# Will this change to a Trainium2 kernel pass its check?

The kernel runs 3 model parts in a row (gemma1b, dsv2, olmo1) on the 8 cores of one Trainium2 chip. It is written with Tile and Bass and kept as a source tree under src/, which a build step joins into one file. The check builds it, runs it in the instruction-level simulator with the race detector on, and compares the outputs with a reference. The source before the change passes.

## The change

~~~diff
--- a/src/common/stream.py
+++ b/src/common/stream.py
@@ -5,13 +5,19 @@
     def __init__(self, k, depth=16):
         self.k, self.depth, self.count = k, depth, 0
         self.ring = [k.tc.alloc_semaphore(f"stream{i}") for i in range(depth)]
-    def load(self, out, in_, after=(), run=None):
+        self.issued = []
+    def load(self, out, in_, after=(), run=None, ahead=None):
         sp = self.k.sp
         sp.wait(after)
         turn, slot = divmod(self.count, self.depth)
         self.count += 1
         if turn:
             sp.wait(Mark(self.ring[slot], 16 * turn))
+        if ahead:
+            sp.wait(self.issued[-ahead])
         sp.eng.dma_start(out=out, in_=in_, **({"max_dma_last_dim": run} if run else {})).then_inc(self.ring[slot], 16)
-        return Mark(self.ring[slot], 16 * (turn + 1))
+        self.issued.append(Mark(self.ring[slot], 16 * (turn + 1)))
+        return self.issued[-1]
+    def pieces(self, pairs, after=(), run=None, ahead=None):
+        return [self.load(out, in_, after, run, ahead) for out, in_ in pairs]
 
--- a/src/dsv2/inputs.py
+++ b/src/dsv2/inputs.py
@@ -12,13 +12,15 @@
     kv, raw = tiles(k.ins["dsv2_w_kv"], 0, 16), k.sb["d_wkv_raw"]
     k.m["d_wkv_raw"] = [k.stream.load(raw[:, :, 0:128], kv[:, :, bass.ds((k.sp_pid // 2) * 128, 128)], after),
                         k.stream.load(raw[:, :, 128:192], kv[:, :, 512:576])]
-def load_tiles(k, name, k0, k1, after=()):
+def load_tiles(k, name, k0, k1, after=(), ahead=None):
     out = {"w_q": "d_wq_raw", "w_lift": "d_lift", "w_o": "d_wo"}[name]
-    k.m.setdefault(("loaded", out), []).append(k.stream.load(k.sb[out][:, k0:k1, :], tiles(k.ins[f"dsv2_{name}"], k0, k1), after))
-def load_up(k, name, k0, after=()):
-    k1 = k0 + 4
-    out = k.sb[f"d_{name}"][:, FF * k0 : FF * k1].rearrange("p (k c) -> p k c", c=FF)
-    k.m.setdefault(f"d_{name}", []).append(k.stream.load(out, tiles(k.ins[f"dsv2_w_{name}"], k0, k1), after))
+    step = 4 if ahead else k1 - k0
+    pairs = [(k.sb[out][:, i : i + step, :], tiles(k.ins[f"dsv2_{name}"], i, i + step)) for i in range(k0, k1, step)]
+    k.m.setdefault(("loaded", out), []).append(k.stream.pieces(pairs, after, ahead=ahead))
+def load_up(k, name, after=(), ahead=None):
+    out = k.sb[f"d_{name}"][:, 0 : 16 * FF].rearrange("p (k c) -> p k c", c=FF)
+    src = tiles(k.ins[f"dsv2_w_{name}"], 0, 16)
+    k.m[f"d_{name}"] = k.stream.pieces([(out[:, i, :], src[:, i, :]) for i in range(16)], after, ahead=ahead)
 def pad(k, after):
     k.pool.wait(after)
     for name in ("d_gate", "d_up"):
@@ -27,9 +29,11 @@
     for rows in (slice(32, 64), slice(64, 128)):
         k.pool.wait(k.pool.last)
         k.m["d_down zeros"] = k.pool.done(k.nc.gpsimd.memset(k.sb["d_down"][rows, 5, :], 0.0))
-def load_down(k, hidden, after):
-    for j in hidden:
+def load_down(k, after, ahead=None):
+    pairs = []
+    for j in range(6):
         rows = 128 if j < 5 else HIDDEN[5][1]
-        src = k.ins["dsv2_w_down"][128 * j : 128 * j + rows, :]
-        k.m.setdefault("d_down", []).append(k.stream.load(k.sb["d_down"][0:rows, j, :], src, [after, k.m["folded"], k.m["d_down zeros"]], run=1024))
+        for cols in (slice(0, 1024), slice(1024, 2048)):
+            pairs.append((k.sb["d_down"][0:rows, j, cols], k.ins["dsv2_w_down"][128 * j : 128 * j + rows, cols]))
+    k.m["d_down"] = k.stream.pieces(pairs, [after, k.m["folded"], k.m["d_down zeros"]], run=1024, ahead=ahead)
 
--- a/src/phases/dsv2.py
+++ b/src/phases/dsv2.py
@@ -15,18 +15,11 @@
     lift.values(k, g, d)
     lift.scale_keys(k, g, 0, a)
     lift.scale_keys(k, g, 1, b)
-def stream_for_mlp(k, part):
-    if part == 0:
-        inputs.load_up(k, "gate", 0, [k.m["y", 0].ready, k.m["x1", 2], k.m["y_attn", 1]])
-        inputs.load_up(k, "gate", 4, k.m["y", 1].ready)
-        inputs.load_up(k, "gate", 8, k.m["yr", 1].ready)
-    elif part == 1:
-        inputs.load_tiles(k, "w_o", 0, 16, k.m["kvT", 0].ready)
-        for name, k0 in (("gate", 12), ("up", 0), ("up", 4), ("up", 8)):
-            inputs.load_up(k, name, k0)
-        inputs.load_up(k, "up", 12, k.m["d_mix", 0])
-    else:
-        inputs.load_down(k, range(6), k.m["xg", 0])
+def stream_for_mlp(k):
+    inputs.load_up(k, "gate", [k.m["x1", 2], k.m["y_attn", 1]], 3)
+    inputs.load_tiles(k, "w_o", 0, 16, ahead=2)
+    inputs.load_up(k, "up", ahead=3)
+    inputs.load_down(k, (), 2)
 def first_half(k):
     project.latents(k, 0, 4)
     late_end(k)
@@ -53,7 +46,6 @@
     attend.scores(k, 1, 0, 4)
     attend.scores(k, 1, 1, 5)
     out.send(k, 0, 2)
-    stream_for_mlp(k, 2)
     finish.spread_rows(k, 1)
     mlp.zero_rows(k)
     attend.softmax(k, 1, (4, 5))
@@ -66,8 +58,7 @@
     attend.mix(k, 1, 0, 0)
     attend.mix(k, 1, 1, 1)
 def dsv2_attention(k):
-    stream_for_mlp(k, 0)
+    stream_for_mlp(k)
     first_half(k)
-    stream_for_mlp(k, 1)
     second_half(k)
 
--- a/src/phases/mlp.py
+++ b/src/phases/mlp.py
@@ -1,4 +1,5 @@
 from src.common import act_tables
+from src.common.warm import warm
 from src.dsv2 import fold
 from src.dsv2 import inputs as d_inputs
 from src.gemma1b import attend, finish, inputs, mlp, out
@@ -45,10 +46,11 @@
         if n > 2:
             fold.fold_tile(k, "wq", n - 3)
     d_inputs.zero_down(k)
-    late(k, 0)
+    warm(k, 6, 6)
     finish.start(k, 0, 7)
     fold.fold_tile(k, "wq", 3)
     finish.end(k, 0, 4)
+    late(k, 0)
     late(k, 1)
     finish.send(k, 0, 5)
     fold.fold_tile(k, "wq", 4)
~~~

## Review

The change moves DMA loads for the dsv2 MLP earlier and drops several waits. How does src/phases/dsv2.py order stream_for_mlp and the halves, and on which marks do the old loads wait?

~~~text
$ cat -n src/phases/dsv2.py | sed -n '1,75p'
1	from src.dsv2 import attend, inputs, lift, mlp, out, project
2	from src.gemma1b import finish
3	from src.gemma1b import mlp as g_mlp
4	from src.phases.mlp import gemma1b_down, late_end
5	def queries(k, g, banks):
6	    for part, bank in zip((2, 0, 1), banks):
7	        project.query_tile(k, g, part, bank)
8	    project.rotate_queries(k, g, banks[0])
9	def lift_half(k, g, banks):
10	    a, b, c, d = banks
11	    lift.latent_squares(k, g)
12	    lift.keys(k, g, 0, a)
13	    lift.keys(k, g, 1, b)
14	    lift.latent_scales(k, g, c)
15	    lift.values(k, g, d)
16	    lift.scale_keys(k, g, 0, a)
17	    lift.scale_keys(k, g, 1, b)
18	def stream_for_mlp(k, part):
19	    if part == 0:
20	        inputs.load_up(k, "gate", 0, [k.m["y", 0].ready, k.m["x1", 2], k.m["y_attn", 1]])
21	        inputs.load_up(k, "gate", 4, k.m["y", 1].ready)
22	        inputs.load_up(k, "gate", 8, k.m["yr", 1].ready)
23	    elif part == 1:
24	        inputs.load_tiles(k, "w_o", 0, 16, k.m["kvT", 0].ready)
25	        for name, k0 in (("gate", 12), ("up", 0), ("up", 4), ("up", 8)):
26	            inputs.load_up(k, name, k0)
27	        inputs.load_up(k, "up", 12, k.m["d_mix", 0])
28	    else:
29	        inputs.load_down(k, range(6), k.m["xg", 0])
30	def first_half(k):
31	    project.latents(k, 0, 4)
32	    late_end(k)
33	    project.rotate_keys(k, 0, 5)
34	    queries(k, 0, (5, 6, 7))
35	    g_mlp.late_product(k, 2)
36	    lift_half(k, 0, (4, 5, 2, 3))
37	    project.latents(k, 1, 0)
38	    attend.scores(k, 0, 0, 6)
39	    attend.scores(k, 0, 1, 7)
40	    attend.softmax(k, 0, (6, 7))
41	    project.rotate_keys(k, 1, 1)
42	    queries(k, 1, (5, 0, 1))
43	    attend.turn_probs(k, 0, 0, 2)
44	    attend.turn_probs(k, 0, 1, 3)
45	    attend.mix(k, 0, 0, 6)
46	    attend.mix(k, 0, 1, 7)
47	    finish.spread_rows(k, 0)
48	def second_half(k):
49	    gemma1b_down(k, 2)
50	    lift_half(k, 1, (4, 5, 0, 1))
51	    out.w_o(k, 0, 3)
52	    out.residual(k, 0, 3)
53	    attend.scores(k, 1, 0, 4)
54	    attend.scores(k, 1, 1, 5)
55	    out.send(k, 0, 2)
56	    stream_for_mlp(k, 2)
57	    finish.spread_rows(k, 1)
58	    mlp.zero_rows(k)
59	    attend.softmax(k, 1, (4, 5))
60	    finish.turn_all_rows(k, 0, (0, 1))
61	    finish.start(k, 2, 6)
62	    finish.turn_all_rows(k, 1, (2, 3))
63	    finish.end(k, 2, 7)
64	    attend.turn_probs(k, 1, 0, 2)
65	    attend.turn_probs(k, 1, 1, 3)
66	    attend.mix(k, 1, 0, 0)
67	    attend.mix(k, 1, 1, 1)
68	def dsv2_attention(k):
69	    stream_for_mlp(k, 0)
70	    first_half(k)
71	    stream_for_mlp(k, 1)
72	    second_half(k)
~~~

The lines showed that the old loads waited on y 0 and 1 ready, yr 1 ready, kvT 0 ready, d_mix 0 and xg 0, and that the new ones keep x1 2 and y_attn 1. Hazards to decide: SBUF overlap of d_gate, d_up, d_wo and d_down with tiles still live, and blocked SP order. Where is the SBUF layout defined?

~~~text
$ grep -rnE 'd_gate|d_up|d_wo\b|d_down|stream_for_mlp|load_up|load_down|load_tiles|"w_o"' src
src/olmo1/inputs.py:14:def load_wo(k, after):
src/gemma1b/inputs.py:37:    k.m["w_o"] = k.stream.load(k.sb["w_o"][:], tiles(k.ins["gemma1b_w_o"], 0, 2))
src/gemma1b/inputs.py:38:def load_up(k, name, part, k0, k1, after=()):
src/gemma1b/inputs.py:42:def load_down(k, k0, k1, after=()):
src/gemma1b/plan.py:7:        ("w_q", [128, 9, 256], BF), ("w_o", [128, 2, 1152], BF),
src/gemma1b/out.py:8:    k.pe.wait(k.m["mixT", a], k.m["w_o"])
src/gemma1b/out.py:14:            t = mm(k, y, sb["mixT"][:, half, 128 * a : 128 * a + n], sb["w_o"][:, half, cols], half == 0, half == 1, mark=half == 1)
src/phases/last.py:43:    inputs.load_wo(k, k.m["d_mix", 1].read)
src/phases/mlp.py:7:    inputs.load_up(k, "w_up", 1, 0, 9, k.m["hT", 0])
src/phases/mlp.py:9:    d_inputs.load_tiles(k, "w_lift", 0, 4)
src/phases/mlp.py:10:    inputs.load_down(k, 0, 3)
src/phases/mlp.py:11:    inputs.load_down(k, 3, 7)
src/phases/mlp.py:12:    d_inputs.load_tiles(k, "w_q", 0, 16, [k.m["head scale", "q", 1], k.m["xo"]])
src/phases/attention.py:26:        inputs.load_up(k, "w_gate", 0, k0, k0 + 3)
src/phases/attention.py:29:        inputs.load_up(k, "w_up", 0, k0, k0 + 3)
src/phases/attention.py:120:    inputs.load_up(k, "w_up", 0, 6, 9, k.m["w parts", 0].ready)
src/phases/attention.py:121:    inputs.load_up(k, "w_gate", 1, 0, 9)
src/phases/dsv2.py:18:def stream_for_mlp(k, part):
src/phases/dsv2.py:20:        inputs.load_up(k, "gate", 0, [k.m["y", 0].ready, k.m["x1", 2], k.m["y_attn", 1]])
src/phases/dsv2.py:21:        inputs.load_up(k, "gate", 4, k.m["y", 1].ready)
src/phases/dsv2.py:22:        inputs.load_up(k, "gate", 8, k.m["yr", 1].ready)
src/phases/dsv2.py:24:        inputs.load_tiles(k, "w_o", 0, 16, k.m["kvT", 0].ready)
src/phases/dsv2.py:26:            inputs.load_up(k, name, k0)
src/phases/dsv2.py:27:        inputs.load_up(k, "up", 12, k.m["d_mix", 0])
src/phases/dsv2.py:29:        inputs.load_down(k, range(6), k.m["xg", 0])
src/phases/dsv2.py:56:    stream_for_mlp(k, 2)
src/phases/dsv2.py:69:    stream_for_mlp(k, 0)
src/phases/dsv2.py:71:    stream_for_mlp(k, 1)
src/dsv2/inputs.py:15:def load_tiles(k, name, k0, k1, after=()):
src/dsv2/inputs.py:16:    out = {"w_q": "d_wq_raw", "w_lift": "d_lift", "w_o": "d_wo"}[name]
src/dsv2/inputs.py:18:def load_up(k, name, k0, after=()):
src/dsv2/inputs.py:24:    for name in ("d_gate", "d_up"):
src/dsv2/inputs.py:29:        k.m["d_down zeros"] = k.pool.done(k.nc.gpsimd.memset(k.sb["d_down"][rows, 5, :], 0.0))
src/dsv2/inputs.py:30:def load_down(k, hidden, after):
src/dsv2/inputs.py:34:        k.m.setdefault("d_down", []).append(k.stream.load(k.sb["d_down"][0:rows, j, :], src, [after, k.m["folded"], k.m["d_down zeros"]], run=1024))
src/dsv2/mlp.py:17:    return [_product(k, g, j, w, bank) for w, bank in zip(("d_gate", "d_up"), banks)]
src/dsv2/mlp.py:40:    k.pe.wait(k.m["d_down"], k.m["d_hid", g], k.banks.free[bank])
src/dsv2/mlp.py:44:            t = mm(k, y[:, s, :], sb["d_down"][:, j, 128 * m : 128 * m + 128], sb[f"d_hid{g}"][:, j, :], j == 0, j == 5, mark=j == 5)
src/dsv2/plan.py:5:    row("C", 0, ("d_wq", [128, 9, 384], BF), ("d_wkv", [128, 9, 192], BF), ("d_lift", [128, 4, 512], BF), ("d_wo", [128, 16, 256], BF),
src/dsv2/plan.py:6:        ("d_down", [128, 6, 2048], BF))
(44 lines in all)
~~~

The grep pointed to src/dsv2/plan.py lines 5 and 6 for d_wo and d_down in row C. At which offsets do those tiles and d_gate and d_up lie?

~~~text
$ cat -n src/dsv2/plan.py | sed -n '1,50p'
1	from src.common.kit import BF, F32
2	from src.dsv2.config import EACH, FF, GROUPS, PAD
3	def place(k):
4	    row = k.sb.row
5	    row("C", 0, ("d_wq", [128, 9, 384], BF), ("d_wkv", [128, 9, 192], BF), ("d_lift", [128, 4, 512], BF), ("d_wo", [128, 16, 256], BF),
6	        ("d_down", [128, 6, 2048], BF))
7	    at = row("C", 24704, ("d_wq_raw", [128, 16, 384], BF), ("d_wkv_raw", [128, 16, 192], BF))
8	    assert at <= k.sb.at["d_down"] + 5 * 4096
9	    row("A", 0, ("d_gate", [128, 16 * FF + PAD], BF), ("d_up", [128, 16 * FF + PAD], BF))
10	    at = row("D", 43712, *((f"yr{h}", [128, 8, 11, 16], BF) for h in (0, 1)),
11	             *((f"kvT{h}", [128, 512], BF) for h in (0, 1)), *((f"kv_src{h}", [128, 64], BF) for h in (0, 1)),
12	             *((f"k_raw{h}", [128, 128], BF) for h in (0, 1)))
13	    at = row("D", at, ("qn", [128, 2, 256], BF), ("q_raw", [128, 256], BF), ("q_rot", [128, 256], BF), ("d_t1", [128, 128], F32),
14	        ("d_t2", [128, 128], F32), ("d_cosT", [128, 256], BF), ("d_sinT", [128, 256], BF), ("d_mix_src", [128, 2, 128], BF),
15	        ("k_rot", [128, 256], BF), ("kn", [128, 2, 256], BF), ("fold", [128, 384], F32))
16	    assert k.sb.at["fold"] == 58304 and at <= 60096
17	    row("D", 56768, ("fold2", [128, 384], F32))
18	    row("D", 60096, ("x2", [128, 2, 256], F32))
19	    row("D", 0, ("lat_sq0", [128, 4, 128], BF), ("lat_r0", [128, 128], F32), ("d_prob0", [128, 2, 128], F32), ("d_probn0", [128, 2, 128], BF),
20	        ("d_probT0", [128, 2, 128], BF), ("d_v", [128, 2, 256], BF), ("d_mix0", [128, 8, 2, 128], BF))
21	    row("D", 8704, ("lat_sq1", [128, 4, 128], BF), ("lat_r1", [128, 128], F32), ("d_probn1", [128, 2, 256], BF), ("d_probT1", [128, 2, 256], BF))
22	    row("D", 13312, ("d_mix1", [128, 8, 2, 128], BF))
23	    row("D", 17408, ("xg1", [128, 8, 258], BF), ("d_prob1", [128, 2, 256], F32))
24	    row("D", 27136, ("xg0", [128, 8, 258], BF), ("xg_src", [128, 2, 258], BF))
25	    row("D", 2560, ("x2_sq", [128, 2, 256], BF))
26	    row("D", 0, ("r2", [128, 256], F32), ("d_a", [128, 6, EACH], BF))
27	    row("D", 3584, ("y1_tok", [128, 2, 256], BF), *((f"d_hid{g}", [128, 6, EACH], BF) for g in range(GROUPS)), ("y1b", [128, 2, 256], BF))
28	    row("D", 8704, *((f"d_y_src{g}", [128, 8, 2, EACH], BF) for g in range(GROUPS)))
29	    for g, place_ in enumerate((21536, 32768)):
30	        row("D", place_, (f"d_y_dst{g}", [128, 8, 2, EACH], BF))
~~~

The grep pointed to src/gemma1b/plan.py line 7 for other tiles. Which tiles of the Gemma part share the same rows and where do they lie?

~~~text
$ cat -n src/gemma1b/plan.py | sed -n '1,60p'
1	from src.common.kit import BF, F32
2	from src.gemma1b.config import EACH, FF, GROUPS, KT, OWN, PAD
3	BLOCK = 8704
4	def place(k):
5	    row = k.sb.row
6	    row("A", 0, ("x_tok", [128, 3, 1152], BF), ("xT", [128, 9, 384], BF), ("w_k", [128, 9, 256], BF), ("w_v", [128, 9, 256], BF),
7	        ("w_q", [128, 9, 256], BF), ("w_o", [128, 2, 1152], BF),
8	        *((f"w_{way}{a}", [128 - 64 * a, 1152], BF) for way in ("src", "dst") for a in (0, 1)))
9	    row("B", 0, ("w_gate", [128, KT * FF + PAD], BF), ("w_up", [128, KT * FF + PAD], BF), ("w_down", [128, 7, 1152], BF))
10	    row("B", 24576, *((f"y0_side{g}", [128, KT, 128], BF) for g in (0, 1)))
11	    row("D", 43712, ("y0_rows0", [128, 1152], BF))
12	    row("D", 58560, ("y0_rows1", [128, 768], BF))
13	    row("D", 59840, ("pairs", [128, 64], BF), ("pairs8", [64, 32], BF))
14	    k.sb.tiny("y0_rows2", [128, 384], BF)
15	    row("C", 22656, ("junk", [128, 3, 1152], BF), ("x48", [48, 1152], BF))
16	    at = row("D", 0, ("mask", [128, 2, 384], BF), ("cos", [128, 3, 128], BF), ("sin", [128, 3, 128], BF), ("head_gains", [1, 512], BF),
17	             ("ck", [128, 3, 256], F32), ("sk", [128, 3, 256], F32), ("cq", [128, 2, 256], F32), ("sq", [128, 2, 256], F32),
18	             ("kT", [128, 2, 384], BF), ("qT", [128, 2, 192], BF), ("v", [128, 3, 256], BF), ("t1", [128, 2, 256], F32),
19	             ("t2", [128, 2, 256], F32), ("kr", [128, 3, 256], BF), ("prob", [128, 2, 384], F32), ("probn", [128, 2, 384], BF),
20	             ("probT", [128, 3, 192], BF))
21	    at = row("D", at, ("mixT", [128, 2, 192], BF), ("cos_q", [128, 2, 128], BF), ("sin_q", [128, 2, 128], BF))
22	    assert at <= 32768
23	    at = row("D", 32768, ("xo", [128, KT, OWN], BF), ("x1", [128, KT, OWN], F32), ("nsq", [128, KT, OWN], BF), ("yg", [128, KT, OWN], F32))
24	    for g in range(GROUPS):
25	        at = row("D", at, (f"h_src{g}", [128, KT, EACH], BF), (f"yr_src{g}", [128, KT + 2, EACH], BF))
26	    at = row("D", at, ("y0_tok", [16, 1152], BF))
27	    assert at <= 43712
28	    for g in range(GROUPS):
29	        row("D", BLOCK * g + 4096, (f"y_src{g}", [128, 1152], BF), (f"y_dst{g}", [128, 1152], BF))
30	    row("D", BLOCK * 2, ("hT2", [128, 8, KT, EACH], BF), ("hid2", [128, 7, 128], BF), ("gate2", [128, 7, 128], BF))
31	    at = row("D", 43712, *((f"hT{g}", [128, 8, KT, EACH], BF) for g in (0, 1)), *((f"hid{g}", [128, 7, 128], BF) for g in (0, 1)),
32	             ("act1", [128, 2, 128], BF))
33	    assert at <= 58304
~~~

The two plan files showed d_gate and d_up at row A from 0, over x_tok, xT, w_k, w_v, w_q, w_o, w_src and w_dst, and d_down at row C over d_wq_raw, d_wkv_raw and junk. The diff showed sp.wait(after) in the load path. Where are Mark, wait, done and the engine wrappers defined, and who uses the stream object?

~~~text
$ grep -rnE 'class |def wait|def done|stream\.|Stream\(|\.sp\b|nc\.sync|sp_pid' src
src/olmo1/inputs.py:7:    k.m["keys", n] = k.stream.load(out, rows, after)
src/olmo1/inputs.py:10:    k.m["o_w", i] = [k.stream.load(k.sb["o_w"][:, i, k0 : k0 + 8], tiles(w, k0, k0 + 8), after) for k0 in (0, 8)]
src/olmo1/inputs.py:13:    k.m["o_v", part] = k.stream.load(out, _slots(k.ins["olmo1_v_past"], 16 * part, 16), after)
src/olmo1/inputs.py:15:    k.m["o_wo"] = k.stream.load(k.sb["o_wo"][:], tiles(k.ins["olmo1_w_o"], 0, 16), after)
src/main.py:28:    store = lambda out, in_: nc.sync.dma_start(out=out, in_=in_, cond=k.sp_pid == 0, max_dma_last_dim=2304)
src/gemma1b/inputs.py:19:    k.m["x"].append(k.stream.load(k.sb["x_tok"][:, 2, :], k.ins["gemma1b_x"][256:384, :]))
src/gemma1b/inputs.py:27:    k.m[name] = k.stream.load(*_by_row(k, name), after)
src/gemma1b/inputs.py:35:    k.m["x48"] = [k.stream.load(x48[16 * g : 16 * g + 16, :], x[bass.ds(k.sp_pid * 16 + 128 * g, 16), :]) for g in range(GROUPS)]
src/gemma1b/inputs.py:37:    k.m["w_o"] = k.stream.load(k.sb["w_o"][:], tiles(k.ins["gemma1b_w_o"], 0, 2))
src/gemma1b/inputs.py:41:    k.m.setdefault((name, part), []).append(k.stream.load(out, tiles(k.ins[f"gemma1b_{name}"], k0, k1)[:, :, c0:c1], after))
src/gemma1b/inputs.py:45:        k.m.setdefault("w_down", []).append(k.stream.load(k.sb["w_down"][:, k0:full, :], tiles(down, k0, full), after))
src/gemma1b/inputs.py:47:        k.m.setdefault("w_down", []).append(k.stream.load(k.sb["w_down"][0:n, 6, :], down[768:864, :], after))
src/phases/last.py:69:        k.finished.output(k.sp, name)
src/common/finished.py:1:class Finished:
src/common/finished.py:4:        self.lanes = (k.pe, k.act, k.dve, k.pool, k.sp)
src/common/finished.py:13:    def done(self):
src/common/kit.py:14:class Kit:
src/common/kit.py:22:        self.sp = Lane(tc, nc.sync, "sp")
src/common/kit.py:25:        self.stream = Stream(self)
src/common/kit.py:33:        self.sp_pid, self.pool_pid = nc.sync.partition_id(), nc.gpsimd.partition_id()
src/common/arena.py:5:class Arena:
src/common/banks.py:2:class Banks:
src/common/stream.py:4:class Stream:
src/common/stream.py:9:        sp = self.k.sp
src/common/lanes.py:1:class Mark:
src/common/lanes.py:4:class Lane:
src/common/lanes.py:9:    def done(self, inst):
src/common/lanes.py:14:    def wait(self, *marks):
src/common/consts.py:24:class Batch:
src/common/exchange.py:4:class Exchange:
src/dsv2/inputs.py:13:    k.m["d_wkv_raw"] = [k.stream.load(raw[:, :, 0:128], kv[:, :, bass.ds((k.sp_pid // 2) * 128, 128)], after),
src/dsv2/inputs.py:14:                        k.stream.load(raw[:, :, 128:192], kv[:, :, 512:576])]
src/dsv2/inputs.py:17:    k.m.setdefault(("loaded", out), []).append(k.stream.load(k.sb[out][:, k0:k1, :], tiles(k.ins[f"dsv2_{name}"], k0, k1), after))
src/dsv2/inputs.py:21:    k.m.setdefault(f"d_{name}", []).append(k.stream.load(out, tiles(k.ins[f"dsv2_w_{name}"], k0, k1), after))
src/dsv2/inputs.py:34:        k.m.setdefault("d_down", []).append(k.stream.load(k.sb["d_down"][0:rows, j, :], src, [after, k.m["folded"], k.m["d_down zeros"]], run=1024))
src/build.py:43:class Module:
src/build.py:112:            self.edit(n.lineno, line.index(n.name.encode(), line.index(b"class " if isinstance(n, ast.ClassDef) else b"def ", n.col_offset) + 4), n.name, self.prefix + n.name)
~~~

The grep pointed to src/common/exchange.py line 4. Which engine issues the sends of an exchange, and what do its ready and read marks mean?

~~~text
$ cat -n src/common/exchange.py | sed -n '1,60p'
1	from concourse import mybir
2	from src.common.lanes import Mark
3	F32 = mybir.dt.float32
4	class Exchange:
5	    def __init__(self, k):
6	        self.k, self.sends = k, 0
7	        self.all_read = []
8	    def _send(self, after, out, in_, **word):
9	        pool = self.k.pool
10	        pool.wait(after)
11	        n, self.sends = self.sends, self.sends + 1
12	        arrived, read = self.k.tc.alloc_semaphore(f"arrived{n}"), self.k.tc.alloc_semaphore(f"read{n}")
13	        trigger = pool.eng.remote_dma_broadcast_einops(out, in_, remote_sem=arrived, local_sem=read, **word)
14	        mark = Mark(arrived, trigger.ins.remote_sem_inc())
15	        mark.read = Mark(read, pool.eng.remote_dma_broadcast_local_sem_inc)
16	        mark.ready = after
17	        self.all_read.append(mark.read)
18	        return mark
19	    def prime(self):
20	        sb = self.k.sb
21	        if "prime_src" not in sb.tensors:
22	            self.k.m["prime_src"] = self.k.pool.done(self.k.nc.gpsimd.memset(sb.tiny("prime_src", [128, 2], F32)[:], 0.0))
23	        landing = sb.tiny(f"prime{self.sends}", [128, 8, 2], F32)
24	        self.all_read.append(self.gather(landing[:], sb["prime_src"][:], "R p c -> S p R c", after=[self.k.m["prime_src"]]))
25	    def gather(self, out, in_, word=None, after=()):
26	        return self._send(after, out, in_, repeat=word or "R p f -> S R p f")
27	    def scatter(self, out, in_, word, after=()):
28	        return self._send(after, out, in_, rearrange=word)
~~~

Mark ready is the list of marks that the send waits for, and for y 0 and y 1 ready, yr 1 ready and kvT 0 ready these were marks of local engines and not arrivals; sends are issued by k.pool. How do w_src, w_dst, y_attn and x1 depend on each other in src/gemma1b/out.py, and does a wait cover the read mark of the w_src send?

~~~text
$ cat -n src/gemma1b/out.py | sed -n '1,75p'
1	from src.common.kit import ALU, F32
2	from src.common.norms import over_tiles, over_tokens, pooled_end, pooled_start, squares, token_scale
3	from src.common.ops import act_copy, copy, mm, tt
4	from src.gemma1b.attend import ROWS
5	from src.gemma1b.config import D, EACH, KT, OWN
6	def partial(k, a, banks):
7	    sb, n, src = k.sb, ROWS[a], k.sb[f"w_src{a}"]
8	    k.pe.wait(k.m["mixT", a], k.m["w_o"])
9	    parts = []
10	    for c, bank in enumerate(banks):
11	        k.pe.wait(k.banks.free[bank])
12	        cols, y = slice(384 * c, 384 * c + 384), k.banks.acc(bank, n, 384)
13	        for half in (0, 1):
14	            t = mm(k, y, sb["mixT"][:, half, 128 * a : 128 * a + n], sb["w_o"][:, half, cols], half == 0, half == 1, mark=half == 1)
15	        lane = k.act if c == 1 else k.dve
16	        lane.wait(t)
17	        e = k.banks.free[bank] = act_copy(k, src[:, cols], y) if c == 1 else copy(k.dve, src[:, cols], y)
18	        parts.append(e)
19	    k.m["w parts", a] = k.exchange.scatter(sb[f"w_dst{a}"][:], src[:], "R (S q) c -> S (R q) c", after=parts)
20	def over_heads(k, a, bank):
21	    k.pe.wait(k.m["w parts", a], k.m["heads16"], k.m["heads8"], k.banks.free[bank])
22	    n = ROWS[a] // 8
23	    out = k.banks.acc(bank, 128, 2 * KT * n).rearrange("p (r k t) -> p k r t", r=2, k=KT)
24	    for m in range(KT):
25	        t = mm(k, out[:, m], k.sb[f"w_dst{a}"][:, 128 * m : 128 * m + 128], k.sb["heads8" if a else "heads16"][:], True, True, mark=m == KT - 1)
26	    k.m["y_attn", a] = t
27	def own(g):
28	    return slice(EACH * g, EACH * g + EACH)
29	def norm_room(k, g):
30	    return k.sb["nsq"][:, :, own(g)], k.sb["yg"][:, :, own(g)]
31	def norm_start(k, g, y, ready, gain):
32	    sq, yg = norm_room(k, g)
33	    a = k.m["norm sq", g] = squares(k, y, ready, sq)
34	    k.dve.wait(a, k.m["gains"])
35	    k.m["norm gained", g] = tt(k.dve, yg, y, over_tokens(gain, EACH), ALU.mult)
36	    return k.m["norm gained", g]
37	def norm_end(k, g, bank):
38	    (sq, yg), scale = norm_room(k, g), k.sb["n_scale"][:, own(g)]
39	    c = token_scale(k, sq, k.m["norm sq", g], scale, D, bank)
40	    k.dve.wait(k.m["norm gained", g], c)
41	    return tt(k.dve, yg, yg, over_tiles(scale, KT), ALU.mult)
42	def _natural(x, count):
43	    return x.rearrange("p k (g t r) -> p g k t r", g=count, r=2)
44	def _gain_first(k, a, y_bank):
45	    sb, first, count = k.sb, 2 * a, 2 - a
46	    cols = slice(EACH * first, EACH * (first + count))
47	    y = k.banks.acc(y_bank, 128, 2 * KT * 8 * count).rearrange("p (r k g t) -> p g k t r", r=2, k=KT, g=count)
48	    sq = [squares(k, y[:, i], k.m["y_attn", a], _natural(sb["nsq"][:, :, cols], count)[:, i]) for i in range(count)]
49	    gain = k.g["g_a2"].unsqueeze(2).unsqueeze(3).to_broadcast([128, KT, EACH // 2, 2])
50	    k.dve.wait(sq, k.m["gains"])
51	    for i in range(count):
52	        out = _natural(sb["yg"][:, :, cols], count)[:, i]
53	        k.m["norm gained", first + i] = k.banks.free[y_bank] = tt(k.dve, out, y[:, i], gain, ALU.mult)
54	    return sq, cols
55	def first_norm(k, y_bank, bank):
56	    sq, cols = _gain_first(k, 0, y_bank)
57	    scale = k.sb.tiny("n_scale", [128, OWN], F32)[:, cols]
58	    k.m["scale1"] = token_scale(k, k.sb["nsq"][:, :, cols], sq, scale, D, bank)
59	def second_start(k, g, scale=None, ready=None):
60	    sb, t, (_, yg) = k.sb, own(g), norm_room(k, g)
61	    k.dve.wait(k.m["norm gained", g], ready or k.m["scale1"])
62	    a = tt(k.dve, yg, yg, over_tiles(sb["n_scale"][:, t] if scale is None else scale, KT), ALU.mult)
63	    k.dve.wait(a, k.m["xo"])
64	    b = k.m["x1", g] = tt(k.dve, sb["x1"][:, :, t], yg, sb["xo"][:, :, t], ALU.add)
65	    k.dve.wait(b)
66	    k.m["x1 gained", g] = tt(k.dve, yg, sb["x1"][:, :, t], over_tokens(k.g["g_m"], EACH), ALU.mult)
67	    return a
68	def second_squares(k, g):
69	    k.m["x1 sq", g] = squares(k, k.sb["x1"][:, :, own(g)], k.m["x1", g], norm_room(k, g)[0])
70	def _h(k, g, scale, ready):
71	    k.dve.wait(k.m["x1 gained", g], ready)
72	    k.m["h", g] = tt(k.dve, k.sb[f"h_src{g}"][:], norm_room(k, g)[1], over_tiles(scale, KT), ALU.mult)
73	    return k.m["h", g]
74	def send(k, g, after=()):
75	    k.m["hT", g] = k.exchange.gather(k.sb[f"hT{g}"][:], k.sb[f"h_src{g}"][:], "R p k t -> S p R k t", after=[k.m["h", g], *after])
~~~

The plan of row A puts the w_src and w_dst tiles under d_up. What are the dsv2 sizes FF, PAD and HIDDEN?

~~~text
$ grep -rnE . src/dsv2/config.py
1:TOKENS, D, FF = 256, 2048, 684
2:YT = 9
3:SCALE = 0.093819419
4:EPS = 1e-6
5:HIDDEN = [(128 * j, min(128, FF - 128 * j)) for j in range(6)]
6:PAD = 128 * 6 - FF
7:GROUPS, EACH = 2, 128
~~~

FF 684 and PAD 84 give (16*684+84)*2 = 22056 bytes, so d_up covers w_src1, whose send is read from SBUF. The first list of uses was cut at 40 of 44 lines, so not every use is known. Which lines of the tree name the tiles that lie under row A and C, or test a read mark of a send?

~~~text
$ grep -rnE '\.read\b|all_read|"folded"|"d_wq_raw"|_raw\"|"x48"|"junk"|"y1T"|"xo"\]|x_tok|f"w_(src|dst)' src
src/olmo1/project.py:14:    k.m["y1T"] = k.exchange.gather(k.sb["y1T"][:].rearrange("p r m t -> p r (m t)"), k.sb["y1_first"][:].rearrange("p m t -> p (m t)"), "R p f -> S p R f",
src/olmo1/project.py:17:    sb, y = k.sb, k.sb["y1T"][:].rearrange("p r m t -> p (r m) t")
src/olmo1/project.py:18:    mean, t = column_sums(k, bank, [y[:, j, :] for j in range(16)], sb["over2048"][:], [k.m["y1T"], k.m["over2048"]])
src/olmo1/project.py:19:    k.dve.wait(k.m["y1T"], t)
src/olmo1/plan.py:7:    row("A", 44160, ("y1T", [128, 8, 2, 48], BF))
src/gemma1b/inputs.py:16:        batch.load(k.sb["x_tok"][:, i, :], x[:, i, :])
src/gemma1b/inputs.py:19:    k.m["x"].append(k.stream.load(k.sb["x_tok"][:, 2, :], k.ins["gemma1b_x"][256:384, :]))
src/gemma1b/inputs.py:34:    x, x48 = k.ins["gemma1b_x"], k.sb["x48"]
src/gemma1b/inputs.py:35:    k.m["x48"] = [k.stream.load(x48[16 * g : 16 * g + 16, :], x[bass.ds(k.sp_pid * 16 + 128 * g, 16), :]) for g in range(GROUPS)]
src/gemma1b/turn_x.py:12:        t = turn(k, k.banks.turn(b, 128, 128, 128 * i), k.sb["x_tok"][:, i, bass.ds(kt, 128, step=KT)], k.c["ident"], mark=i == 1)
src/gemma1b/turn_x.py:24:        k.m["rest", n] = turn(k, k.banks.turn(bank, 128, 128, 128 * (kt - 4 * n)), k.sb["x_tok"][:, 2, bass.ds(kt, 128, step=KT)],
src/gemma1b/turn_x.py:39:    k.act.wait(k.m["x"][i], k.m["junk"] if i == 2 else None)
src/gemma1b/turn_x.py:40:    k.m["x_ssq", i] = activate(k, sb["junk"][:, i, :], sb["x_tok"][:, i, :], ACT.Square, accum=sb["x_ssq"][:, i : i + 1])
src/gemma1b/turn_x.py:69:    k.pe.wait(k.m["x48"], k.banks.free[bank])
src/gemma1b/turn_x.py:71:        t = turn(k, k.banks.turn(bank, 128, OWN, OWN * kt), k.sb["x48"][:, 128 * kt : 128 * kt + 128], k.c["ident"][0:48, 0:48], mark=kt == KT - 1)
src/gemma1b/turn_x.py:73:    k.m["xo"] = k.banks.free[bank] = copy(k.dve, k.sb["xo"][:], k.banks.turn(bank, 128, 432).rearrange("p (k t) -> p k t", k=KT))
src/gemma1b/plan.py:6:    row("A", 0, ("x_tok", [128, 3, 1152], BF), ("xT", [128, 9, 384], BF), ("w_k", [128, 9, 256], BF), ("w_v", [128, 9, 256], BF),
src/gemma1b/plan.py:15:    row("C", 22656, ("junk", [128, 3, 1152], BF), ("x48", [48, 1152], BF))
src/gemma1b/finish.py:53:    k.m["y0 read"] = k.m["rows", "y0_2"].read
src/gemma1b/qkv.py:38:    k.act.wait(k.m["proj", what, i], k.m.get("junk"))
src/gemma1b/qkv.py:39:    a = k.m["junk"] = activate(k, sb["junk"][0:n, 2, 0:256], src, ACT.Square, accum=ssq)
src/gemma1b/out.py:7:    sb, n, src = k.sb, ROWS[a], k.sb[f"w_src{a}"]
src/gemma1b/out.py:19:    k.m["w parts", a] = k.exchange.scatter(sb[f"w_dst{a}"][:], src[:], "R (S q) c -> S (R q) c", after=parts)
src/gemma1b/out.py:25:        t = mm(k, out[:, m], k.sb[f"w_dst{a}"][:, 128 * m : 128 * m + 128], k.sb["heads8" if a else "heads16"][:], True, True, mark=m == KT - 1)
src/gemma1b/out.py:63:    k.dve.wait(a, k.m["xo"])
src/gemma1b/out.py:64:    b = k.m["x1", g] = tt(k.dve, sb["x1"][:, :, t], yg, sb["xo"][:, :, t], ALU.add)
src/phases/last.py:43:    inputs.load_wo(k, k.m["d_mix", 1].read)
src/phases/last.py:84:    k.pool.wait(k.exchange.all_read)
src/phases/mlp.py:12:    d_inputs.load_tiles(k, "w_q", 0, 16, [k.m["head scale", "q", 1], k.m["xo"]])
src/schedule.py:11:    k.pool.wait(k.exchange.all_read)
src/common/consts.py:75:    raw = k.sb.tiny("gains_raw", [sum(n for _, _, n in GAINS) + 2, 128], BF)
src/common/consts.py:82:    raw = k.sb["gains_raw"]
src/common/consts.py:88:    raw, at = k.sb["gains_raw"], 0
src/common/exchange.py:7:        self.all_read = []
src/common/exchange.py:15:        mark.read = Mark(read, pool.eng.remote_dma_broadcast_local_sem_inc)
src/common/exchange.py:17:        self.all_read.append(mark.read)
src/common/exchange.py:24:        self.all_read.append(self.gather(landing[:], sb["prime_src"][:], "R p c -> S p R c", after=[self.k.m["prime_src"]]))
src/dsv2/inputs.py:12:    kv, raw = tiles(k.ins["dsv2_w_kv"], 0, 16), k.sb["d_wkv_raw"]
src/dsv2/inputs.py:13:    k.m["d_wkv_raw"] = [k.stream.load(raw[:, :, 0:128], kv[:, :, bass.ds((k.sp_pid // 2) * 128, 128)], after),
src/dsv2/inputs.py:16:    out = {"w_q": "d_wq_raw", "w_lift": "d_lift", "w_o": "d_wo"}[name]
(54 lines in all)
~~~

The grep showed no wait on w parts 1 read before the end. The new load_down still waits on folded, but no listing showed the body of the fold. Which engines read d_wkv_raw and d_wq_raw, and is folded the last of the marks?

~~~text
$ cat -n src/dsv2/fold.py | sed -n '1,60p'
1	from src.common.kit import ACT, ALU, BF
2	from src.common.ops import activate, copy, stt, ts, turn
3	def _pairs(out, src, temp):
4	    if out.shape[1] == 192:
5	        return [(out, src, temp)]
6	    by_head = lambda a: a.rearrange("p (h c) -> p h c", h=2)
7	    return [(by_head(out[:, 0:256]), by_head(src)[:, :, 0:128], by_head(temp)[:, :, 0:128]),
8	            (by_head(out[:, 256:384]), by_head(src)[:, :, 128:192], by_head(temp)[:, :, 128:192])]
9	def fold_tile(k, what, j):
10	    sb, dve, g, room = k.sb, k.dve, k.g["d_a"], ("fold", "fold2")[j % 2]
11	    dest, raw, n = sb[f"d_{what}"], sb[f"d_{what}_raw"], {"wkv": 192, "wq": 384}[what]
12	    temp, ready = sb[room][:, 0:n], [k.m.get(f"d_{what}_raw"), k.m.get(("loaded", f"d_{what}_raw")), k.m["gains"]]
13	    dve.wait(ready)
14	    if j < 7:
15	        k.act.wait(ready, k.m.get(("folded", room)))
16	        dve.wait(activate(k, temp, raw[:, j + 9, :], ACT.Copy, scale=g[:, j + 9 : j + 10]))
17	    for out, src, t in _pairs(dest[:, j, :], raw[:, j, :], temp):
18	        if j < 7:
19	            a = stt(dve, out, src, g[:, j : j + 1], t, ALU.mult, ALU.add)
20	        else:
21	            a = ts(dve, out, src, g[:, j : j + 1], ALU.mult)
22	    k.m["folded"] = k.m["folded", room] = k.m[f"d_{what}"] = a
23	def fold_lift(k, j):
24	    k.act.wait(k.m["loaded", "d_lift"], k.m["gains"])
25	    k.m["d_lift"] = activate(k, k.sb["d_lift"][:, j, :], k.sb["d_lift"][:, j, :], ACT.Copy, scale=k.g["d_c"][:, j : j + 1])
26	def _wide(k):
27	    return k.sb["fold"][:].bitcast(BF)[:, 0:512].rearrange("p (a b c d) -> p a b c d", a=2, b=2, c=4)
28	def spread_tables(k):
29	    k.pool.wait(k.m["dsv2_small"])
30	    for at, name in enumerate(("cos", "sin")):
31	        for i in (0, 1):
32	            k.m["wide"] = copy(k.pool, _wide(k)[:, at, i], k.sb[f"d_{name}"][:, i, :].unsqueeze(1).to_broadcast([128, 4, 32]))
33	def turn_tables(k, bank):
34	    wide = _wide(k)
35	    k.pe.wait(k.m["wide"], k.banks.free[bank])
36	    for at in (0, 1):
37	        for i in (0, 1):
38	            src = wide[:, at, i].rearrange("p a b -> p (a b)")
39	            t = turn(k, k.banks.turn(bank, 128, 128, 256 * at + 128 * i), src, k.c["ident"], mark=i == 1)
40	    k.act.wait(t)
41	    from_psum = lambda name, at: k.act.done(k.nc.scalar.copy(k.sb[name][:], k.banks.turn(bank, 128, 256, at)))
42	    from_psum("d_cosT", 0)
43	    k.m["d_tables"] = k.banks.free[bank] = from_psum("d_sinT", 256)
44	    k.m["folded", "fold"] = t
~~~

The change moves late(k, 0). What do late_tile, late_product, down_part and up_tile do with banks and the hid2 and hT2 tiles in src/gemma1b/mlp.py?

~~~text
$ cat -n src/gemma1b/mlp.py | sed -n '1,80p'
1	from src.common.kit import ACT, ALU
2	from src.common.ops import act_copy, activate, copy, mm, tt
3	from src.gemma1b.config import EACH, FF, HIDDEN, KT
4	def up_tile(k, g, j, banks):
5	    sb, pe, (h0, size), slot = k.sb, k.pe, HIDDEN[j], j % 2
6	    for w, bank in zip(("w_gate", "w_up"), banks):
7	        pe.wait(k.m["hT", g], k.m[w, int(j > 3)], k.m["pad"], k.banks.free[bank])
8	        for kt in range(KT):
9	            t = mm(k, k.banks.acc(bank, 128, 128), sb[w][:, FF * kt + h0 : FF * kt + h0 + 128], sb[f"hT{g}"][:, :, kt, :],
10	                   kt == 0, kt == KT - 1, mark=kt == KT - 1)
11	        if w == "w_gate":
12	            k.act.wait(t, k.m.get(("act1 free", slot)))
13	            a = k.banks.free[bank] = activate(k, sb["act1"][0:size, slot, :], k.banks.acc(bank, size, 128), ACT.Gelu_apprx_tanh)
14	    k.dve.wait(a, t)
15	    e = tt(k.dve, sb[f"hid{g}"][0:size, j, :], sb["act1"][0:size, slot, :], k.banks.acc(banks[1], size, 128), ALU.mult)
16	    k.banks.free[banks[1]] = k.m["act1 free", slot] = k.m["hid", g, j] = e
17	def late_tile(k, g, j, banks):
18	    sb, (h0, size) = k.sb, HIDDEN[j]
19	    for w, bank, out in (("w_gate", banks[0], sb["gate2"]), ("w_up", banks[1], sb[f"hid{g}"])):
20	        k.pe.wait(k.m["hT", g], k.banks.free[bank])
21	        for kt in range(KT):
22	            t = mm(k, k.banks.acc(bank, 128, 128), sb[w][:, FF * kt + h0 : FF * kt + h0 + 128], sb[f"hT{g}"][:, :, kt, :],
23	                   kt == 0, kt == KT - 1, mark=kt == KT - 1)
24	        k.dve.wait(t)
25	        k.m["late", g] = k.banks.free[bank] = copy(k.dve, out[0:size, j, :], k.banks.acc(bank, size, 128))
26	    k.m["up done", g] = t
27	LATE = ((slice(0, 128), slice(0, 6)), (slice(0, HIDDEN[-1][1]), slice(6, 7)))
28	def late_gelu(k, g):
29	    k.act.wait(k.m["late", g])
30	    for rows, tiles in LATE:
31	        k.m["late gelu"] = activate(k, k.sb["gate2"][rows, tiles, :], k.sb["gate2"][rows, tiles, :], ACT.Gelu_apprx_tanh)
32	def late_product(k, g):
33	    sb = k.sb
34	    k.dve.wait(k.m["late gelu"])
35	    for rows, tiles in LATE:
36	        hid = sb[f"hid{g}"][rows, tiles, :]
37	        e = tt(k.dve, hid, sb["gate2"][rows, tiles, :], hid, ALU.mult)
38	    for j in range(len(HIDDEN)):
39	        k.m["hid", g, j] = e
40	def down_part(k, g, c, bank, on_act):
41	    sb, pe, cols = k.sb, k.pe, slice(384 * c, 384 * c + 384)
42	    y, src = k.banks.acc(bank, 128, 384), sb[f"y_src{g}"]
43	    pe.wait(k.m["w_down"], k.banks.free[bank])
44	    for j, (_, size) in enumerate(HIDDEN):
45	        pe.wait(k.m["hid", g, j])
46	        t = mm(k, y, sb[f"hid{g}"][0:size, j, :], sb["w_down"][0:size, j, cols], j == 0, j == 6, mark=j == 6)
47	    lane = k.act if on_act else k.dve
48	    lane.wait(t)
49	    e = k.banks.free[bank] = act_copy(k, src[:, cols], y) if on_act else copy(k.dve, src[:, cols], y)
50	    k.m["y part", g, c] = e
51	    if c == 2:
52	        k.m["down 1", g] = t
53	        k.m["y", g] = k.exchange.scatter(sb[f"y_dst{g}"][:], src[:], "R (S t) c -> S (R t) c", after=[k.m["y part", g, i] for i in range(3)])
54	def total(k, g, bank):
55	    y = k.banks.acc(bank, 128, KT * EACH).rearrange("p (k t) -> p k t", k=KT)
56	    k.pe.wait(k.m["y", g], k.m["sum8"], k.banks.free[bank])
57	    for m in range(KT):
58	        t = mm(k, y[:, m], k.sb[f"y_dst{g}"][:, 128 * m : 128 * m + 128], k.sb["sum8"][:], True, True, mark=m == KT - 1)
59	    return y, t
~~~

late_tile waits on hT, and the out.py lines up to 75 did not show the last stages. At which stage are y_attn 1 and x1 2 set and what does hT 2 wait for?

~~~text
$ cat -n src/gemma1b/out.py | sed -n '74,120p'
74	def send(k, g, after=()):
75	    k.m["hT", g] = k.exchange.gather(k.sb[f"hT{g}"][:], k.sb[f"h_src{g}"][:], "R p k t -> S p R k t", after=[k.m["h", g], *after])
76	def second_end(k, g, bank):
77	    scale = k.sb["n_scale"][:, own(g)]
78	    _h(k, g, scale, token_scale(k, norm_room(k, g)[0], k.m["x1 sq", g], scale, D, bank))
79	def late_residual(k, step, y_bank, bank):
80	    sb = k.sb
81	    if step == 0:
82	        total = sb.tiny("n_total", [EACH, 1], F32)[:]
83	        over_heads(k, 1, y_bank)
84	        sq, cols = _gain_first(k, 1, y_bank)
85	        k.m["late scale"] = pooled_start(k, sb["nsq"][:, :, cols], sq, total, D, bank)
86	    elif step == 1:
87	        scale, t = pooled_end(k, sb["n_total"][:], k.m["late scale"], bank)
88	        k.banks.free[bank] = second_start(k, 2, scale, t)
89	        second_squares(k, 2)
90	    elif step == 2:
91	        k.m["late scale"] = pooled_start(k, norm_room(k, 2)[0], k.m["x1 sq", 2], sb["n_total"][:], D, bank)
92	    else:
93	        scale, t = pooled_end(k, sb["n_total"][:], k.m["late scale"], bank)
94	        k.banks.free[bank] = _h(k, 2, scale, t)
95	        send(k, 2)
~~~

hT 2 is sent at stage 3 after x1 2 at stage 1, so x1 2 gives no arrival of hT 2 from other cores. w_src1 at A 34560 to 36864 lies inside d_up, and src/phases/last.py line 43 shows another load that waits on a read mark.

## Verdict

1. The change issues the loads before first_half, pacing them with issued[-ahead]. Waits on y 0 and 1 ready, yr 1 ready, kvT 0 ready, d_mix 0 and xg 0 go; x1 2 and y_attn 1 stay.
2. d_wo (C 14464 to 22656) overlaps no gemma1b or dsv2 tile in the plans read. d_down covers d_wq_raw and d_wkv_raw; fold.py line 22 makes folded the last fold result on dve, and load_down still waits for it. Those waits need no later sync work, so no cycle was seen.
3. Stream.load still waits for the previous turn of a slot before incrementing it, so counts stay ordered.
4. Moving late(k, 0) keeps the banks.free waits.
5. d_up overwrites w_src1 at 34560 to 36864. The "w parts" 1 send reads that tile on its way to the other cores, and exchange.py gives its read mark, which neither the old nor the new load awaits.
6. Before, d_up followed kvT 0.ready, likely behind the late_tile work on pe, which waits hT 2. Another core sends hT 2 only after y_attn 1, so after receiving w parts 1. That likely ordered the reads.
7. Now x1 2 and y_attn 1 prove only what arrived here. w_src1 is not covered. This risk weighs most: likely a data race. The detector's rule for send sources stays open.

Forecast: data race.

## The check

~~~text
tile_stack_gemma1b_dsv2_olmo1.py: 47 modules, 1888 lines
E   concourse.bass_interp.WorkerRaceCondition: Worker process crashed during simulation: 1 (exit code 1), 2 (exit code 1), 3 (exit code 1), 4 (exit code 1), 5 (exit code 1), 6 (exit code 1), 7 (exit code 1)
E   Worker 1 raised bass_rust.RaceCondition: Single-core race (core 0)
E   WRITE(timed_kernel/d_up_169) without proper synchronization with prior op READ(timed_kernel/w_src1_101) that updates read4 to 16, but this WRITE only waited on read4 >= 0. The prior op reads the source of core 0's remote-DMA group 4: 4 of 8 directions arrived; core 0 semaphore 144: arrival value 2, this WRITE is ordered after 16; core 6 semaphore 144: arrival value 2, this WRITE is ordered after 0; core 4 semaphore 144: arrival value 2, this WRITE is ordered after 0; core 3 semaphore 144: arrival value 4, this WRITE is ordered after 0 (semaphore values counted in increments since the start of the program). The current op is SDMA packets on HWDGE queue of SP (qSPDynamicHW) engines 0,1,2,3,4,5,6,7,8,9,10,11,12,13,14,15 (#50 on engine 0).
E   Prior Instruction I-954 :  PL RemoteDMABroadcastHostgenTriggerAnt wait:S[lane_act]>=56 out=[dt.bfloat16@timed_kernel/w_dst1_103_set:[[1152, 64], [1, 1152]]] in=[dt.bfloat16@timed_kernel/w_src1_101_set:[[1152, 64], [1, 1152]]] contiguous_bytes=2304 remote_sem=144 remote_sem_name=arrived4 local_sem_update=SyncUpdate(sync_type='semaphore', id=145, ant_name='read4', update_mode='sem-add-imm', update_value=16, update_reg=None) src_stride_d=2097152 src_stride_i=262144 src_stride_j=0 dst_stride_s=2097152 dst_stride_i=262144 dst_stride_j=0 dim_i=8 dim_j=1 dst_shared=False cce=0 cce_dtype=0 replica_group_size=8 port_peer_only=False  layer=timed_kernel
E   Current Instruction I-1759 :  SP DMACopy wait:S[stream15]>=48 out=[dt.bfloat16@timed_kernel/d_up_169_set+6156:[[11028, 128], [1, 684]]] in=[dt.bfloat16@dsv2_w_up_set+787968:[[684, 128], [1, 684]]] queue=qSPDynamicHW mode=Copy oob_is_err=True cce_op=AluOpType.bypass single_packet=False ant_dge_precooked=True  update:S[stream2]+=16 layer=timed_kernel
E   Prior READ AP: PhysicalAccessPattern(ap=[[1152, 8], [1, 1152]], offset=0, dtype=dt.bfloat16, dynamic_ap_info=None, memref='timed_kernel/w_src1_101', memsetref='timed_kernel/w_src1_101_set', shape_register=None, bass_ap=None)
E   Current WRITE AP: PhysicalAccessPattern(ap=[[11028, 128], [1, 684]], offset=6156, dtype=dt.bfloat16, dynamic_ap_info=None, memref='timed_kernel/d_up_169', memsetref='timed_kernel/d_up_169_set', shape_register=None, bass_ap=None)
E   Shadow view of prior READ:608
E   Shadow view of current WRITE:937
E   Prior Instruction Traceback:
E     File "test_sim_stack_gemma1b_dsv2_olmo1.py", line 1161, in test_tile_stack_gemma1b_dsv2_olmo1
E       _rtest()
E     File "test_sim_stack_gemma1b_dsv2_olmo1.py", line 867, in test_tile_stack_gemma1b_dsv2_olmo1
E       _ret = tile_stack_gemma1b_dsv2_olmo1_kernel(tc, ins, outs)
E     File "src/main.py:26, in tile_stack_gemma1b_dsv2_olmo1_kernel
E       schedule__run(k)
E     File "src/schedule.py:5, in schedule__run
E       phases_mlp__gemma1b_mlp(k)
E     File "src/phases/mlp.py:41, in phases_mlp__gemma1b_mlp
E       step()
E     File "src/phases/mlp.py:20, in <lambda>
E     File "src/gemma1b/out.py:19, in gemma1b_out__partial
E       k.m["w parts", a] = k.exchange.scatter(sb[f"w_dst{a}"][:], src[:], "R (S q) c -> S (R q) c", after=parts)
E     File "src/common/exchange.py:28, in scatter
E       return self._send(after, out, in_, rearrange=word)
E     File "src/common/exchange.py:13, in _send
E       trigger = pool.eng.remote_dma_broadcast_einops(out, in_, remote_sem=arrived, local_sem=read, **word)
E     File "concourse/bass.py", line 830, in remote_dma_broadcast_einops
E   Current Instruction Traceback:
E     File "test_sim_stack_gemma1b_dsv2_olmo1.py", line 1161, in test_tile_stack_gemma1b_dsv2_olmo1
E       _rtest()
E     File "test_sim_stack_gemma1b_dsv2_olmo1.py", line 867, in test_tile_stack_gemma1b_dsv2_olmo1
E       _ret = tile_stack_gemma1b_dsv2_olmo1_kernel(tc, ins, outs)
E     File "src/main.py:26, in tile_stack_gemma1b_dsv2_olmo1_kernel
E       schedule__run(k)
E     File "src/schedule.py:6, in schedule__run
E       phases_dsv2__dsv2_attention(k)
E     File "src/phases/dsv2.py:61, in phases_dsv2__dsv2_attention
E       phases_dsv2__stream_for_mlp(k)
...
E     File "src/common/stream.py:18, in load
E       sp.eng.dma_start(out=out, in_=in_, **({"max_dma_last_dim": run} if run else {})).then_inc(self.ring[slot], 16)
E   caused by RuntimeError: in instruction I-1759: OpDebugInfo(OpDebugInfoData { op_name: None, tensorizer_id: None, filename: Some("tile_stack_gemma1b_dsv2_olmo1.py"), lineno: Some(153), bass_funcname: Some("common_stream__Stream.load"), kernel_name: Some("test_tile_stack_gemma1b_dsv2_olmo1:timed_kernel"), 
E   (The other workers' errors are in this exception's `raised`, and on stderr.)
1 failed
~~~

## Finding the cause

The check reports the access: a RaceCondition between the w_src1 read of the send and the d_up write. Four of the eight directions had arrived, but of the arrivals listed the write was ordered only after the one at core 0 itself. Does a wait of the d_up loads on the read mark of w parts 1 order the two and let the kernel pass?

The detector names the d_up load (I-1759, stream.py line 18) writing bytes of w_src1 while the send of out.py line 19 (I-954, read4) may still be reading them. The load waited on read4 >= 0, and 4 of 8 directions had arrived. w_src1 at A 34560 to 36864 lies inside d_up. The change moved the up loads ahead of first_half and dropped kvT 0.ready, which likely ordered them behind the late tiles on pe; those wait for hT 2, which other cores send after they received w parts 1. In the new stream_for_mlp the line inputs.load_up(k, "up", ahead=3) has the x1 2 and y_attn 1 waits of the gate loads ahead of it, which cover arrivals at this core, beside the slot and ahead waits of the stream itself.

~~~diff
--- a/src/phases/dsv2.py
+++ b/src/phases/dsv2.py
@@ -18,7 +18,7 @@
 def stream_for_mlp(k):
     inputs.load_up(k, "gate", [k.m["x1", 2], k.m["y_attn", 1]], 3)
     inputs.load_tiles(k, "w_o", 0, 16, ahead=2)
-    inputs.load_up(k, "up", ahead=3)
+    inputs.load_up(k, "up", k.m["w parts", 1].read, 3)
     inputs.load_down(k, (), 2)
 def first_half(k):
     project.latents(k, 0, 4)
~~~

The up loads wait until read4 reaches 16, so the race on w_src1 should go away. The wait needs no later work of the sync engine, so no deadlock should follow. w_src0 is likely covered by the arrivals of hT 0 and hT 1. The kernel likely passes the check.

~~~text
tile_stack_gemma1b_dsv2_olmo1.py: 47 modules, 1888 lines
Relative error of output 0 in the simulator: 5.175e-03
Relative error of output 1 in the simulator: 6.809e-03
Relative error of output 2 in the simulator: 7.753e-03
1 passed
~~~

## Why

In src/phases/dsv2.py the change issues the d_up loads before first_half and drops waits that stood ahead of them, kvT 0.ready among them. d_up lies in row A over w_src1, which the "w parts" 1 send of src/gemma1b/out.py line 19 reads. The changed kernel stopped with a RaceCondition on core 0 between that read and a d_up write ordered only after read4 >= 0. With k.m["w parts", 1].read passed to the up loads, and nothing else altered, the check passed. The runs do not isolate which dropped wait had ordered the accesses.

In these runs, with the d_up loads issued before first_half, the waits on x1 2 and y_attn 1 left them unordered with the send's read of w_src1, and adding a wait on that send's read mark ordered them.

Read before the verdict: src/phases/dsv2.py:1-75, src/dsv2/plan.py:1-50, src/gemma1b/plan.py:1-60, src/common/exchange.py:1-60, src/gemma1b/out.py:1-75, src/dsv2/fold.py:1-60, src/gemma1b/mlp.py:1-80, src/gemma1b/out.py:74-120.
